# Will this change to a Trainium2 kernel pass its check?

The kernel runs 3 model parts in a row (pythia410, gru, glmedge) on the 8 cores of one Trainium2 chip. It is written with Tile and Bass and kept as a source tree under src/, which a build step joins into one file. The check builds it, runs it in the instruction-level simulator with the race detector on, and compares the outputs with a reference. The source before the change passes.

## The change

~~~diff
--- a/src/common/arena.py
+++ b/src/common/arena.py
@@ -13,6 +13,8 @@
                 raise ValueError(f"{name} and {other} share bytes in one phase")
         self.regions.append((name, at, at + size, life))
         return self.nc.alloc_sbuf_tensor_at(name, [P, *shape[1:]] if shape[0] == P else list(shape), dtype, offset=self.base + at)
+    def at(self, name):
+        return next(lo for other, lo, _, _ in self.regions if other == name)
     def table(self, prefix, rows, at, life=(0, 9)):
         out = {}
         for name, shape, dtype, *own in rows:
--- a/src/glmedge/loads.py
+++ b/src/glmedge/loads.py
@@ -5,14 +5,16 @@
     m.cs_in = [stream.load(m.csb[r:64:2, a:a + 1], i[k].rearrange("o n -> n o"), m.cs_clear)
                for a, k in enumerate(("cos", "sin")) for r in range(2)]
 def keys(m, stream, i, q):
-    src = i["k_past"].rearrange("b o (j s) e -> s (b o) j e", s=P)[:, 4 * q:4 * q + 4]
+    src = i["k_past"].rearrange("b o (s j) e -> s (b o) j e", s=P)[:, 4 * q:4 * q + 4]
     m.kc_in[q] = stream.load(m.kc[:, q % 2], src, m.kc_free[q % 2])
 def values(m, stream, i):
-    src = i["v_past"].rearrange("b o (j s) e -> s (b o) j e", s=P)
+    src = i["v_past"].rearrange("b o (s j) e -> s (b o) j e", s=P)
     m.vc_in = [stream.load(m.vc[:, 12 * a:12 * a + 12], src[:, 12 * a:12 * a + 12]) for a in range(2)]
-def weights(m, stream, i, *free):
-    w = {k: i[k].rearrange("(k p) c -> p k c", p=P) for k in ("w_q", "w_k", "w_v", "w_o")}
-    m.wkv_in = [stream.load(m.wkv[:, :, 0:P], w["w_k"], *free), stream.load(m.wkv[:, :, P:2 * P], w["w_v"])]
-    m.wq_in = [stream.load(m.wq[:, 8 * a:8 * a + 8, :], w["w_q"][:, 8 * a:8 * a + 8, :]) for a in range(2)]
-    m.wo_in = stream.load(m.wo[:], w["w_o"])
+def kv_weights(m, stream, i):
+    m.wkv_in = [stream.load(m.wkv[:, :, a * P:(a + 1) * P], i[k].rearrange("(k p) c -> p k c", p=P)) for a, k in enumerate(("w_k", "w_v"))]
+def q_weights(m, stream, i, *free):
+    src = i["w_q"].rearrange("(k p) c -> p k c", p=P)
+    m.wq_in = [stream.load(m.wq[:, 8 * a:8 * a + 8, :], src[:, 8 * a:8 * a + 8, :], *free) for a in range(2)]
+def out_weights(m, stream, i, *free):
+    m.wo_in = stream.load(m.wo[:], i["w_o"].rearrange("(k p) c -> p k c", p=P), *free)
 
--- a/src/glmedge/plan.py
+++ b/src/glmedge/plan.py
@@ -3,19 +3,18 @@
 from src.glmedge.config import B, G, KT
 BG = B * G
 def early():
-    return [("kT", (P, B, 2, P), BF16), ("vc", (P, B, 2, P), BF16), ("kc", (P, 2, 4, 2, P), BF16), ("csb", (P, 2), BF16),
+    return [("wkv", (P, KT, 256), BF16), ("kT", (P, B, 2, P), BF16), ("vc", (P, B, 2, P), BF16), ("kc", (P, 2, 4, 2, P), BF16), ("csb", (P, 2), BF16),
             ("csf", (P, 2), F32), ("swap", (P, 64, 2), BF16), ("rt", (P, P), BF16), ("sel", (BG, B), BF16), ("one", (P, 1), F32), ("ident32", (P, P), F32),
             ("yg", (P, CORES, 48), BF16), ("y", (P, CORES, B), BF16), ("sqy", (P, CORES, B), BF16), ("h", (P, KT, B), BF16),
-            ("rs", (P, 4, B), F32), ("qkv", (P, 6, B), BF16), ("qT", (P, B, G), BF16), ("kn", (P, B), BF16), ("vn", (B, P), BF16),
+            ("rs", (P, 3, B), F32), ("qkv", (P, 6, B), BF16), ("qT", (P, B, G), BF16), ("kn", (P, B), BF16), ("vn", (B, P), BF16),
             ("pr", (P, B, G), F32), ("sT", (P, 2, BG), F32), ("mx", (BG, 2), F32), ("p", (BG, 257), F32), ("den", (BG, 2), F32),
             ("pb", (BG, 257), BF16), ("pn", (BG, B), BF16), ("pT", (P, 2, BG), BF16), ("pnT", (B, BG), BF16),
             ("mixb", (P, G, B), BF16), ("mixg", (P, CORES, BG), BF16), ("y2T", (P, 2, 48), BF16), ("y2b", (48, 256), BF16)]
-def late():
-    return [("wq", (P, KT, 512), BF16), ("wkv", (P, KT, 256), BF16), ("wo", (P, KT, 256), BF16)]
-def place(arena, at, late_at):
+def place(arena, at):
     t, end = arena.table("e", early(), at)
-    u, _ = arena.table("e", late(), late_at, (5, 9))
-    m = SimpleNamespace(**t, **u)
+    t["wq"] = arena.place("e_wq", (P, KT, 512), BF16, arena.at("p_wqkv"), (4, 9))
+    t["wo"] = arena.place("e_wo", (P, KT, 256), BF16, arena.at("p_wup"), (5, 9))
+    m = SimpleNamespace(**t)
     m.kc_in, m.kc_free = {}, [None] * 2
     return m, end
 
--- a/src/glmedge/project.py
+++ b/src/glmedge/project.py
@@ -16,7 +16,7 @@
     pe.wait(a)
     a = pe.mark(chain(pe, bank.f32(B), [(k.avg[:], m.sqy[:, i, :]) for i in range(CORES)]))
     dve.wait(a)
-    read, m.rs_in = rsqrt(dve, m.rs[:, 3, :], bank.f32(B), EPS, [m.rs[:, i, :] for i in range(3)])
+    read, m.rs_in = rsqrt(dve, m.rs[:, 2, :], bank.f32(B), EPS, [m.rs[:, i, :] for i in range(3)])
     bank.free = (read,)
     yield
 def project(L, m, ring):
@@ -30,7 +30,7 @@
         yield
     a = pe.mark(ins)
     dve.wait(a, m.rs_in)
-    m.qkv_in = dve.mark(dve.eng.tensor_tensor(m.qkv[:], out, m.rs[:, 3, :].unsqueeze(1).to_broadcast([P, 6, B]), op=ALU.mult))
+    m.qkv_in = dve.mark(dve.eng.tensor_tensor(m.qkv[:], out, m.rs[:, 2, :].unsqueeze(1).to_broadcast([P, 6, B]), op=ALU.mult))
     bank.free = (m.qkv_in,)
     yield
 def rotate(L, m, k, ring):
--- a/src/gru/mlp.py
+++ b/src/gru/mlp.py
@@ -32,10 +32,10 @@
     b = pe.mark(chain(pe, bank.f32(n), [(k.avg[:], m.sq[:, i, 0:n]) for i in range(KT)]))
     yield
     dve.wait(b)
-    read, r = rsqrt(dve, m.rs[:, 3, 0:n], bank.f32(n), EPS, [m.rs[:, i, 0:n] for i in range(3)])
+    read, r = rsqrt(dve, m.rs[:, 2, 0:n], bank.f32(n), EPS, [m.rs[:, i, 0:n] for i in range(3)])
     bank.free = (read,)
     dve.wait(r)
-    m.norm_in = dve.mark(dve.eng.tensor_tensor(sq, c, m.rs[:, 3, 0:n].unsqueeze(1).to_broadcast([P, KT, n]), op=ALU.mult))
+    m.norm_in = dve.mark(dve.eng.tensor_tensor(sq, c, m.rs[:, 2, 0:n].unsqueeze(1).to_broadcast([P, KT, n]), op=ALU.mult))
     yield
 def widen(L, m, ring, X, s0, s1):
     pe, act, n = L.pe, L.act, (s1 - s0) * B
--- a/src/gru/plan.py
+++ b/src/gru/plan.py
@@ -7,7 +7,7 @@
             ("wdn", (P, 2 * KT, P), BF16), ("brow", (1, 3, P), BF16), ("h0", (B, 9, P), BF16), ("hT", (P, STEPS + 1, KT, B), BF16),
             ("th", (P, 2 * B), F32), ("mine", (P, 2, B), BF16), *gates, ("bup", (P, 2), F32),
             ("x1", (P, STEPS * B), F32), ("x1b", (P, P), BF16), ("xa", (P, KT, P), BF16), ("cc", (P, KT, P), BF16),
-            ("sq", (P, KT, P), BF16), ("rs", (P, 4, P), F32), ("hid", (P, 2, P), BF16), ("hg", (P, CORES, 2, P), BF16),
+            ("sq", (P, KT, P), BF16), ("rs", (P, 3, P), F32), ("hid", (P, 2, P), BF16), ("hg", (P, CORES, 2, P), BF16),
             ("y1b", (P, P), BF16), ("rows", (P, P), BF16)]
 def place(arena, at):
     t, end = arena.table("g", table(), at)
--- a/src/main.py
+++ b/src/main.py
@@ -29,10 +29,9 @@
         A = Arena(nc, base)
         fixed, at = A.table("k", consts.table() + vector_table(), 0)
         w.k = SimpleNamespace(**fixed)
-        front = at
         w.p, _, at = p_plan.place(A, at)
         w.g, at = g_plan.place(A, at)
-        w.e, at = e_plan.place(A, at, front)
+        w.e, at = e_plan.place(A, at)
         print("arena end", at, "of", SIZE)
         banks = all_banks(nc, stack)
         w.ring, w.g.banks = Ring(banks[0:6]), banks[6:8]
--- a/src/pythia410/ln.py
+++ b/src/pythia410/ln.py
@@ -1,7 +1,7 @@
 from src.common.names import ALU, BF16, P
 from src.common.norms import rsqrt
 from src.common.pe import turn
-from src.pythia410.config import EPS, KT, XR
+from src.pythia410.config import EPS, KT, XR, D
 def ln(L, m, k, ring, c):
     pe, act, dve = L.pe, L.act, L.dve
     e = dve.eng
@@ -25,7 +25,7 @@
         pe.wait(a, k.ready)
         tx = bank.bf16(BF16, KT, P)
         for i in range(KT):
-            ins = turn(pe, tx[:, i, :], m.xh[:, j, i * P:(i + 1) * P], k.ident)
+            ins = turn(pe, tx[:, i, :], m.xh[:, j, i:D:KT], k.ident)
         m.xh_free[j] = b = pe.mark(ins)
         act.wait(b, m.xT_free[c % 2])
         m.xT_in[t] = act.mark(act.eng.copy(m.xT[:, c % 2, :, j * P:(j + 1) * P], tx))
--- a/src/pythia410/loads.py
+++ b/src/pythia410/loads.py
@@ -1,20 +1,20 @@
 from src.common.names import P, bass
 from src.pythia410.config import NT, XR
-def vectors(v, stream, i):
-    for name in ("g_a", "b_a", "g_m", "b_m", "b_up", "b_o", "b_down"):
-        v.load(stream, "p_" + name, i[name][:])
+def vectors(m, stream, i):
+    cols = (("g_a", 0, 8), ("b_a", 8, 8), ("g_m", 16, 8), ("b_m", 24, 8), ("b_up", 32, 4), ("b_o", 36, 1), ("b_down", 37, 1))
+    m.vec_in = [stream.load(m.vecb[:, at:at + n], i[name].rearrange("(p k) -> p k", p=P)) for name, at, n in cols]
 def small(m, stream, i):
     for a, k in enumerate(("b_q", "b_k", "b_v")):
         m.brow_in = stream.load(m.brow[:, a, :], i[k].rearrange("(o p) -> o p", o=1))
         m.brow_ins = getattr(m, "brow_ins", []) + [m.brow_in]
-    m.cs_in = [stream.load(m.cs[:, a], i[k].rearrange("(t p) n -> p t n", p=P)) for a, k in enumerate(("cos", "sin"))]
+    m.csr_in = [stream.load(m.csr[:, a, :], i[k].rearrange("(t p) n -> t (p n)", p=P)) for a, k in enumerate(("cos", "sin"))]
 def x_tile(m, stream, i, t):
     m.x_in[t] = stream.load(m.xin[:, t % XR, :], i["x"][t * P:(t + 1) * P, :], m.x_free.get(t - XR))
 def qkv_weights(m, stream, i):
-    m.wqkv_in = [stream.load(m.wqkv[:, :, a * P:(a + 1) * P], i[k].rearrange("(k p) c -> p k c", p=P)) for a, k in enumerate(("w_q", "w_k", "w_v"))]
+    m.wqkv_in = [stream.load(m.wqkv[:, :, a * P:(a + 1) * P], i[k].rearrange("(p k) c -> p k c", p=P)) for a, k in enumerate(("w_q", "w_k", "w_v"))]
 def up_weights(m, stream, i):
-    m.wup_in = [stream.load(m.wup[:, 4 * a:4 * a + 4, :], i["w_up"].rearrange("(k p) c -> p k c", p=P)[:, 4 * a:4 * a + 4, :]) for a in range(2)]
+    m.wup_in = [stream.load(m.wup[:, 4 * a:4 * a + 4, :], i["w_up"].rearrange("(p k) c -> p k c", p=P)[:, 4 * a:4 * a + 4, :]) for a in range(2)]
 def down_weights(m, stream, i, pid):
-    m.wdn_in = [stream.load(m.wo[:], i["w_o"][:, :]), stream.load(m.wdn[:], i["w_down"].rearrange("(k p) c -> p k c", p=P))]
+    m.wdn_in = [stream.load(m.wo[:], i["w_o"][:, :]), stream.load(m.wdn[:], i["w_down"].rearrange("(p k) c -> p k c", p=P))]
     m.xc_in = stream.load(m.xc[:], i["x"].rearrange("(t p) c -> p t c", p=P)[:, :, bass.ds(pid * P, P)])
 
--- a/src/pythia410/plan.py
+++ b/src/pythia410/plan.py
@@ -2,21 +2,22 @@
 from src.common.names import BF16, CORES, F32, P
 from src.pythia410.config import CH, D, KT, NT, T, XR
 def front():
-    return [("wqkv", (P, KT, 384), BF16), ("xin", (P, XR, D), BF16), ("xh", (P, 2, D), BF16), ("xT", (P, 2, KT, CH), BF16),
+    return [("wqkv", (P, KT, 384), BF16, (0, 3)), ("xin", (P, XR, D), BF16, (0, 3)), ("xh", (P, 2, D), BF16, (0, 3)), ("xT", (P, 2, KT, CH), BF16),
             ("wup", (P, KT, 512), BF16), ("xb", (P, 2, 2, CH), BF16), ("sq", (P, 2, 2, CH), BF16), ("tn", (P, 2, 2, CH), BF16)]
 def back():
     return [("bqkv", (P, 6, 64), F32), ("brow", (1, 3, P), BF16), ("bup", (P, 4), F32), ("bout", (P, 1), F32),
-            ("cs", (P, 2, NT, 8), BF16), ("st", (P, 2, 2, 6), F32), ("mv", (P, 2, 2), F32), ("rs", (P, 2), F32), ("sc", (P, 3, 2), F32),
+            ("vecb", (P, 38), BF16), ("vec", (P, 38), F32), ("cs", (P, 2, 8, NT), BF16), ("st", (P, 2, 2, 6), F32), ("mv", (P, 2, 2), F32), ("rs", (P, 2), F32), ("sc", (P, 3, 2), F32),
             ("fr", (P, 2, 4, 16), F32), ("m4", (P, 2, 4, 4, 8), F32), ("qb", (P, 2, 4, 64), BF16),
             ("wdn", (P, 4, D), BF16), ("wo", (P, D), BF16), ("qk", (66, 4, T), BF16), ("va", (P, NT, 2, 65), BF16),
             ("mx", (P, 2, 2, 4), F32), ("nm", (P, 2, 2), BF16), ("pT", (P, 4, NT, P), BF16), ("rc", (P, 2, 2), F32),
             ("mix", (P, 2, 2, 64), BF16), ("mixT", (P, 2, CH), BF16), ("hid", (P, 2, 4, CH), BF16),
-            ("part", (P, CORES, CH), BF16), ("recv", (P, CORES, CH), BF16), ("a4", (P, 4, CH), F32), ("a2", (P, 2, CH), F32),
+            ("part", (P, CORES, CH), BF16), ("recv", (P, CORES, CH), BF16, (1, 5)), ("a4", (P, 4, CH), F32), ("a2", (P, 2, CH), F32),
             ("xc", (P, NT, P), BF16), ("y0T", (P, CH), BF16), ("odd", (P, 4, P), BF16), ("rowsT", (P, 2, P), BF16),
             ("xg", (P, CORES, 512), BF16)]
 def place(arena, at):
     f, mid = arena.table("p", front(), at, (0, 4))
     b, end = arena.table("p", back(), mid, (0, 5))
+    b["csr"] = arena.place("p_csr", (NT, 2, 1024), BF16, at=arena.at("p_recv"), life=(0, 0))
     m = SimpleNamespace(**f, **b)
     m.x_in, m.x_free, m.xh_free, m.xT_in, m.xT_free = {}, {}, [None] * 2, {}, [None] * 2
     m.qb_free, m.qk_in, m.v_in, m.nm_in, m.nm_free, m.pT_in, m.pT_free = [None] * 2, {}, {}, {}, [None] * 2, {}, [None] * 4
--- a/src/pythia410/prepare.py
+++ b/src/pythia410/prepare.py
@@ -1,6 +1,6 @@
 from src.common.names import ALU, BF16, P
-from src.common.pe import chain
-from src.pythia410.config import KT, T
+from src.common.pe import chain, turn
+from src.pythia410.config import KT, NT, T
 def constants(L, m, k):
     g = L.pool.eng
     a = L.pool.mark(g.memset(m.va[:, :, :, 64:65], 1.0))
@@ -9,33 +9,47 @@
     m.ones_in = L.pool.mark(g.affine_select(m.qk[64:66, 2:4, :], m.qk[64:66, 2:4, :], pattern=[[-1, 2], [0, T]],
                                             compare_op=ALU.is_equal, fill=0.0, base=0, channel_multiplier=1))
     L.pool.wait(m.ones_in)
-def qkv(L, m, v, k, ring):
+def angles(L, m, k, ring):
     pe, dve = L.pe, L.dve
     bank = ring.take(pe)
-    pe.wait(v.ready, *m.wqkv_in, *m.brow_ins)
+    pe.wait(k.ready, *m.csr_in)
+    out = bank.bf16(BF16, 16, NT)
+    for a in range(2):
+        for n in range(8):
+            ins = turn(pe, out[:, 8 * a + n, :], m.csr[:, a, n:1024:8], k.ident)
+    a = pe.mark(ins)
+    dve.wait(a)
+    m.cs_in = dve.mark(dve.eng.tensor_copy(m.cs[:].rearrange("p a n t -> p (a n) t"), out))
+    bank.free = (m.cs_in,)
+def qkv(L, m, k, ring):
+    pe, dve = L.pe, L.dve
+    dve.wait(*m.vec_in)
+    m.vec_ready = dve.mark(dve.eng.tensor_copy(m.vec[:], m.vecb[:]))
+    bank = ring.take(pe)
+    pe.wait(*m.vec_in, *m.wqkv_in, *m.brow_ins)
     out = bank.f32(384)
-    chain(pe, out, [(v.bf16("p_b_a", j).to_broadcast([P, P]), m.wqkv[:, j, :]) for j in range(KT)], last=False)
+    chain(pe, out, [(m.vecb[:, 8 + j:9 + j].to_broadcast([P, P]), m.wqkv[:, j, :]) for j in range(KT)], last=False)
     a = pe.mark(chain(pe, out, [(k.ones[0:1, :], m.brow[:].rearrange("o a p -> o (a p)"))], first=False))
-    dve.wait(a)
+    dve.wait(a, m.vec_ready)
     for j in range(KT):
-        dve.eng.tensor_scalar(m.wqkv[:, j, :], m.wqkv[:, j, :], v.f32("p_g_a", j), None, op0=ALU.mult)
+        dve.eng.tensor_scalar(m.wqkv[:, j, :], m.wqkv[:, j, :], m.vec[:, j:j + 1], None, op0=ALU.mult)
     m.wqkv_ready = dve.mark(dve.eng.tensor_copy(m.bqkv[:].rearrange("p a e -> p (a e)"), out))
     bank.free = (m.wqkv_ready,)
-def up(L, m, v, ring):
+def up(L, m, ring):
     pe, dve = L.pe, L.dve
     bank = ring.take(pe)
-    pe.wait(v.ready, *m.wup_in)
+    pe.wait(*m.wup_in)
     out = bank.f32(4)
     for h in range(4):
-        ins = chain(pe, out[:, h:h + 1], [(m.wup[:, j, h * P:(h + 1) * P], v.bf16("p_b_m", j)) for j in range(KT)])
+        ins = chain(pe, out[:, h:h + 1], [(m.wup[:, j, h:512:4], m.vecb[:, 24 + j:25 + j]) for j in range(KT)])
     a = pe.mark(ins)
     dve.wait(a)
-    b = dve.mark(dve.eng.tensor_tensor(m.bup[:], out, v.f32("p_b_up", 0, 4), op=ALU.add))
-    dve.eng.tensor_tensor(m.bout[:], v.f32("p_b_o"), v.f32("p_b_down"), op=ALU.add)
+    b = dve.mark(dve.eng.tensor_tensor(m.bup[:], out, m.vec[:, 32:36], op=ALU.add))
+    dve.eng.tensor_tensor(m.bout[:], m.vec[:, 36:37], m.vec[:, 37:38], op=ALU.add)
     bank.free = (b,)
     dve.wait(b)
     dve.eng.tensor_scalar(m.bup[:], m.bup[:], 0.5, None, op0=ALU.mult)
     for j in range(KT):
-        ins = dve.eng.tensor_scalar(m.wup[:, j, :], m.wup[:, j, :], v.f32("p_g_m", j), None, op0=ALU.mult)
+        ins = dve.eng.tensor_scalar(m.wup[:, j, :], m.wup[:, j, :], m.vec[:, 16 + j:17 + j], None, op0=ALU.mult)
     m.wup_ready = dve.mark(ins)
 
--- a/src/pythia410/rope.py
+++ b/src/pythia410/rope.py
@@ -2,8 +2,8 @@
 def rope(pool, m, t, j, ready):
     g = pool.eng
     lo, hi = m.fr[:, j, :, 0:8], m.fr[:, j, :, 8:16]
-    cos, sin = (m.cs[:, a, t, :].unsqueeze(1).to_broadcast([P, 4, 8]) for a in (0, 1))
-    pool.wait(ready, *m.cs_in)
+    cos, sin = (m.cs[:, a, :, t].unsqueeze(1).to_broadcast([P, 4, 8]) for a in (0, 1))
+    pool.wait(ready, m.cs_in)
     for a, (u, w) in enumerate(((lo, cos), (hi, sin), (hi, cos), (lo, sin))):
         ins = g.tensor_tensor(m.m4[:, j, a], u, w, op=ALU.mult)
     x = pool.mark(ins)
--- a/src/pythia410/up.py
+++ b/src/pythia410/up.py
@@ -11,7 +11,7 @@
         pe.wait(m.xT_in[2 * c + 1], m.wup_ready)
         for a in range(2):
             h = 2 * hh + a
-            ins = chain(pe, s[:, a, :], [(m.wup[:, i, h * P:(h + 1) * P], m.xT[:, c % 2, i, :]) for i in range(KT)])
+            ins = chain(pe, s[:, a, :], [(m.wup[:, i, h:512:4], m.xT[:, c % 2, i, :]) for i in range(KT)])
             if a == 0:
                 yield
         done = pe.mark(ins)
--- a/src/schedule.py
+++ b/src/schedule.py
@@ -20,7 +20,7 @@
     L, S, Q, k, v, p, g, e = w.L, w.S, w.Q, w.k, w.v, w.p, w.g, w.e
     e_prepare.tables(L, e)
     prepare.constants(L, p, k)
-    loads.vectors(v, Q, w.pi)
+    loads.vectors(p, Q, w.pi)
     g_loads.vectors(v, Q, w.gi, w.pid)
     e_loads.vectors(v, Q, w.ei)
     loads.small(p, Q, w.pi)
@@ -33,9 +33,10 @@
     g_loads.recurrent(g, S, w.gi, w.pid)
     g_loads.mlp(g, S, w.gi)
     e_loads.values(e, S, w.ei)
+    prepare.qkv(L, p, k, w.ring)
+    prepare.angles(L, p, k, w.ring)
     v.turn(L, w.ring.take(L.pe), k.ident, k.ready)
-    prepare.qkv(L, p, v, k, w.ring)
-    prepare.up(L, p, v, w.ring)
+    prepare.up(L, p, w.ring)
     run(g_prepare.state(L, g, k, w.ring), g_prepare.mlp(L, g, v, w.ring), e_prepare.rotation(L, e, k))
 def front(w, c):
     L, p, ring = w.L, w.p, w.ring
@@ -82,7 +83,9 @@
         run(front(w, c), back(w, c), close(w, c))
     run(glm_keys(w))
     p = w.p
-    e_loads.weights(w.e, w.S, w.ei, p.xT_free[0], p.xT_free[1], p.wqkv_done, p.xh_free[0], p.xh_free[1], p.xb_free[0], p.xb_free[1])
+    e_loads.kv_weights(w.e, w.S, w.ei)
+    e_loads.q_weights(w.e, w.S, w.ei, p.wqkv_done, *p.xh_free)
+    e_loads.out_weights(w.e, w.S, w.ei, p.xT_free[0])
     for s in range(8):
         run(gru_step(w, s))
     for n in range(5):
~~~

## Review

The diff moves the glm w_k and w_v weights (wkv) into the early table, places w_q and w_o by the regions p_wqkv and p_wup, and changes layouts of weights, cos and sin. This read is to show in what order the loads and the projections are issued.

~~~text
$ cat -n src/schedule.py | sed -n '1,80p'
1	from src.common.names import BF16, F32, P
2	from src.common.weave import run
3	from src.glmedge import attend as e_attend
4	from src.glmedge import loads as e_loads
5	from src.glmedge import prepare as e_prepare
6	from src.glmedge import project as e_project
7	from src.glmedge.output import output
8	from src.gru import loads as g_loads
9	from src.gru import mlp as g_mlp
10	from src.gru import prepare as g_prepare
11	from src.gru import steps
12	from src.gru.config import GROUPS
13	from src.pythia410 import attend, loads, prepare
14	from src.pythia410.down import down
15	from src.pythia410.ln import ln
16	from src.pythia410.qkv import qkv
17	from src.pythia410.total import total
18	from src.pythia410.up import up
19	def begin(w):
20	    L, S, Q, k, v, p, g, e = w.L, w.S, w.Q, w.k, w.v, w.p, w.g, w.e
21	    e_prepare.tables(L, e)
22	    prepare.constants(L, p, k)
23	    loads.vectors(v, Q, w.pi)
24	    g_loads.vectors(v, Q, w.gi, w.pid)
25	    e_loads.vectors(v, Q, w.ei)
26	    loads.small(p, Q, w.pi)
27	    e_loads.angles(e, Q, w.ei)
28	    for t in range(3):
29	        loads.x_tile(p, S, w.pi, t)
30	    loads.qkv_weights(p, S, w.pi)
31	    loads.up_weights(p, S, w.pi)
32	    loads.down_weights(p, S, w.pi, w.pid)
33	    g_loads.recurrent(g, S, w.gi, w.pid)
34	    g_loads.mlp(g, S, w.gi)
35	    e_loads.values(e, S, w.ei)
36	    v.turn(L, w.ring.take(L.pe), k.ident, k.ready)
37	    prepare.qkv(L, p, v, k, w.ring)
38	    prepare.up(L, p, v, w.ring)
39	    run(g_prepare.state(L, g, k, w.ring), g_prepare.mlp(L, g, v, w.ring), e_prepare.rotation(L, e, k))
40	def front(w, c):
41	    L, p, ring = w.L, w.p, w.ring
42	    for t in range(2 * c, min(2 * c + 2, 10)):
43	        if t not in p.x_in:
44	            loads.x_tile(p, w.S, w.pi, t)
45	    yield from ln(L, p, w.k, ring, c)
46	    yield from qkv(L, p, w.k, ring, c)
47	    yield from up(L, p, ring, c)
48	def back(w, c):
49	    L, p, ring = w.L, w.p, w.ring
50	    for f in (attend.peaks, attend.shift, attend.weights, attend.mix):
51	        for t in (2 * c, 2 * c + 1):
52	            yield from f(L, p, w.k, ring, t)
53	    yield from attend.turn_mix(L, p, w.k, ring, c)
54	    yield from down(L, p, ring, w.X, c)
55	def close(w, c):
56	    yield from total(w.L, w.p, w.k, w.ring, w.X, c, w.y0d)
57	def gru_step(w, s):
58	    yield from steps.drive(w.L, w.g, w.k, w.p.xg, w.p.xg_in, s)
59	    yield from steps.step(w.L, w.g, w.X, s)
60	def gru_rows(w, n):
61	    L, g, ring, (s0, s1) = w.L, w.g, w.ring, GROUPS[n]
62	    yield from g_mlp.project(L, g, w.v, ring, w.X, w.p.odd, s0, s1)
63	    yield from g_mlp.norm(L, g, w.k, ring, s0, s1)
64	    yield from g_mlp.widen(L, g, ring, w.X, s0, s1)
65	    yield from g_mlp.narrow(L, g, w.v, w.k, ring, w.X, w.y1d, w.e.yg[:], s0, s1)
66	def glm_keys(w):
67	    for q in range(6):
68	        e_loads.keys(w.e, w.S, w.ei, q)
69	        yield from e_prepare.keys(w.L, w.e, w.k, w.ring, q)
70	def glm(w):
71	    L, e, k, ring = w.L, w.e, w.k, w.ring
72	    yield from e_project.rms(L, e, w.v, k, ring, w.pid, w.g.yg_in)
73	    yield from e_project.project(L, e, ring)
74	    yield from e_project.rotate(L, e, k, ring)
75	    yield from e_attend.scores(L, e, k, ring)
76	    yield from e_attend.soft(L, e, k, ring)
77	    yield from e_attend.mix(L, e, ring, w.X)
78	    yield from output(L, e, k, ring, w.X, w.pid, w.y2d)
79	def everything(w):
80	    begin(w)
~~~

In begin the loads stand at lines 23 to 35. Hazards named: w_q and w_o over p_wqkv to p_wup, csr over p_recv, vecb waits. The read above did not show how a load is queued. This read is to show what stream.load does with its extra tokens and how its own queue and semaphores order successive loads.

~~~text
$ cat -n src/common/stream.py | sed -n '1,12p'
1	class Stream:
2	    def __init__(self, tc, lane, name, depth):
3	        self.lane, self.k = lane, 0
4	        self.sems = [tc.alloc_semaphore(f"{name}{i}") for i in range(depth)]
5	    def load(self, dst, src, *after):
6	        turn, i = divmod(self.k, len(self.sems))
7	        self.k += 1
8	        self.lane.wait(*after)
9	        if turn:
10	            self.lane.wait((self.sems[i], 16 * turn))
11	        self.lane.eng.dma_start(out=dst, in_=src).then_inc(self.sems[i], 16)
12	        return self.sems[i], 16 * (turn + 1)
~~~

The reads above did not show the entry point. This read is to show the order of placement of the constant, pythia, gru and glm tiles, and the streams S and Q.

~~~text
$ cat -n src/main.py | sed -n '1,49p'
1	from contextlib import ExitStack
2	from types import SimpleNamespace
3	from src import schedule
4	from src.common import consts
5	from src.common.arena import SIZE, Arena
6	from src.common.banks import Ring, all_banks
7	from src.common.exchange import Channel
8	from src.common.lanes import Lanes
9	from src.common.names import BF16, F32, P
10	from src.common.stream import Stream
11	from src.common.vectors import Vectors
12	from src.common.vectors import table as vector_table
13	from src.glmedge import config as e_config
14	from src.glmedge import plan as e_plan
15	from src.gru import config as g_config
16	from src.gru import plan as g_plan
17	from src.pythia410 import config as p_config
18	from src.pythia410 import plan as p_plan
19	CHANNELS = dict(part=2, odd=4, rows=5, state=2, x1=2, hid=2, yg=1, rows1=5, mix=1, y2=1)
20	def input_shard_spec():
21	    return p_config.spec() | g_config.spec() | e_config.spec()
22	def tile_stack_pythia410_gru_glmedge_kernel(tc, ins, outs):
23	    nc = tc.nc
24	    w = SimpleNamespace(pid=nc.partition_id())
25	    w.pi, w.gi, w.ei = ({n.removeprefix(c): a for n, a in ins.items() if n.startswith(c)} for c in (p_config.N, g_config.N, e_config.N))
26	    w.y0d, w.y1d, w.y2d = (nc.dram_tensor(f"y{n}_rows", list(o.shape), BF16) for n, o in enumerate(outs))
27	    base = -(-nc.sbuf_base // 32) * 32
28	    with nc.sbuf_tensor("arena", [P, SIZE // 2], BF16), ExitStack() as stack:
29	        A = Arena(nc, base)
30	        fixed, at = A.table("k", consts.table() + vector_table(), 0)
31	        w.k = SimpleNamespace(**fixed)
32	        front = at
33	        w.p, _, at = p_plan.place(A, at)
34	        w.g, at = g_plan.place(A, at)
35	        w.e, at = e_plan.place(A, at, front)
36	        print("arena end", at, "of", SIZE)
37	        banks = all_banks(nc, stack)
38	        w.ring, w.g.banks = Ring(banks[0:6]), banks[6:8]
39	        with tc.tile_critical(name="all"):
40	            w.L = L = Lanes(tc)
41	            w.S, w.Q = Stream(tc, L.sp, "w", 12), Stream(tc, L.act, "v", 8)
42	            w.X = SimpleNamespace(**{n: Channel(tc, L, n, d) for n, d in CHANNELS.items()})
43	            w.v = Vectors(w.k)
44	            w.k.ready = consts.make(L, w.k)
45	            schedule.everything(w)
46	            for ch in vars(w.X).values():
47	                ch.settle(L.pool)
48	        for o, d in zip(outs, (w.y0d, w.y1d, w.y2d)):
49	            nc.sync.dma_start(out=o[:, :], in_=d[:, :])
~~~

The moved prepare.qkv drops v.ready, yet its chain reads k.ones. This read is to show which engine writes k.ones and what k.ready covers.

~~~text
$ cat -n src/common/consts.py | sed -n '1,14p'
1	from src.common.names import ALU, BF16, FAR, P
2	def table():
3	    return [("ident", (P, P), BF16), ("ones", (P, P), BF16), ("avg", (P, P), BF16), ("mask", (P, 2, P), BF16)]
4	def make(L, k):
5	    pool = L.pool
6	    g = pool.eng
7	    marks = [pool.mark(g.memset(k.ident[:], 0.0)), pool.mark(g.memset(k.mask[:], 0.0))]
8	    g.memset(k.ones[:], 1.0)
9	    g.memset(k.avg[:], 1.0 / 1024)
10	    pool.wait(*marks)
11	    g.affine_select(k.ident[:], k.ident[:], pattern=[[-1, P]], compare_op=ALU.not_equal, fill=1.0, base=0, channel_multiplier=1)
12	    for a, s in ((0, 1), (1, -1)):
13	        ins = g.affine_select(k.mask[:, a, :], k.mask[:, a, :], pattern=[[-s, P]], compare_op=ALU.is_ge, fill=FAR, base=0, channel_multiplier=s)
14	    return pool.mark(ins)
~~~

Pool writes k.ones at line 8, and k.ready marks the last Pool instruction at lines 13 and 14. The new prepare.qkv does not wait for k.ready itself. This read is to show whether v.load waits for Pool, which would order the later brow loads.

~~~text
$ cat -n src/common/vectors.py | sed -n '1,26p'
1	from src.common.names import BF16, F32, P
2	from src.common.pe import turn
3	ROWS = 80
4	def table():
5	    return [("rows", (P, P), BF16), ("col", (P, ROWS), F32), ("colb", (P, ROWS), BF16)]
6	class Vectors:
7	    def __init__(self, t):
8	        self.t, self.at, self.n, self.marks = t, {}, 0, []
9	    def load(self, stream, name, src):
10	        n = src.shape[0] // P
11	        self.marks.append(stream.load(self.t.rows[self.n:self.n + n, :], src.rearrange("(k p) -> k p", p=P)))
12	        self.at[name] = self.n
13	        self.n += n
14	    def turn(self, L, bank, ident, ready):
15	        pe, dve = L.pe, L.dve
16	        pe.wait(ready, *self.marks)
17	        out = bank.bf16(BF16, self.n)
18	        m = pe.mark(turn(pe, out, self.t.rows[0:self.n, :], ident))
19	        dve.wait(m)
20	        dve.mark(dve.eng.tensor_copy(self.t.col[:, 0:self.n], out))
21	        self.ready = dve.mark(dve.eng.tensor_copy(self.t.colb[:, 0:self.n], out))
22	        bank.free = (self.ready,)
23	    def f32(self, name, k=0, n=1):
24	        return self.t.col[:, self.at[name] + k:self.at[name] + k + n]
25	    def bf16(self, name, k=0, n=1):
26	        return self.t.colb[:, self.at[name] + k:self.at[name] + k + n]
~~~

No wait on Pool stands in v.load. So k.ones before k.ready is likely an open race. This read is to show whether ring.take makes PE wait for anything on the first use, which would be the one remaining Pool order before k.ones.

~~~text
$ cat -n src/common/banks.py | sed -n '1,29p'
1	from src.common.names import F32, P
2	class Bank:
3	    def __init__(self, tensor):
4	        self.t, self.free = tensor, ()
5	    def f32(self, *shape):
6	        return self._view(self.t[:, :], shape)
7	    def bf16(self, dtype, *shape):
8	        return self._view(self.t[:, :].bitcast(dtype), shape)
9	    @staticmethod
10	    def _view(ap, shape):
11	        n = 1
12	        for k in shape:
13	            n *= k
14	        ap = ap[:, 0:n]
15	        if len(shape) == 1:
16	            return ap
17	        names = " ".join(f"d{i}" for i in range(len(shape)))
18	        return ap.rearrange(f"p ({names}) -> p {names}", **{f"d{i}": k for i, k in enumerate(shape)})
19	class Ring:
20	    def __init__(self, banks):
21	        self.banks, self.k = banks, 0
22	    def take(self, pe):
23	        bank = self.banks[self.k % len(self.banks)]
24	        self.k += 1
25	        pe.wait(*bank.free)
26	        bank.free = ()
27	        return bank
28	def all_banks(nc, stack):
29	    return [Bank(stack.enter_context(nc.psum_tensor(f"bank{k}", [P, 512], F32))) for k in range(8)]
~~~

ring.take waits for nothing while bank.free is empty, so the first take gives no Pool order. Another hazard is csr in p_recv, which peers write. This read is to show whether a peer's first send into recv waits for the receiver.

~~~text
$ cat -n src/common/exchange.py | sed -n '1,20p'
1	class Channel:
2	    def __init__(self, tc, lanes, name, depth=2):
3	        self.pool, self.depth, self.k = lanes.pool, depth, 0
4	        self.arrive = [tc.alloc_semaphore(f"{name}_arrive{i}") for i in range(depth)]
5	        self.sent = [tc.alloc_semaphore(f"{name}_sent{i}") for i in range(depth)]
6	    def gather(self, dst, src, pattern, *after):
7	        return self._send(dst, src, dict(repeat=pattern), after)
8	    def swap(self, dst, src, pattern, *after):
9	        return self._send(dst, src, dict(rearrange=pattern), after)
10	    def _send(self, dst, src, how, after):
11	        g, (turn, i) = self.pool.eng, divmod(self.k, self.depth)
12	        self.k += 1
13	        self.pool.wait(*after)
14	        ins = g.remote_dma_broadcast_einops(dst, src, remote_sem=self.arrive[i], local_sem=self.sent[i], **how)
15	        return (self.arrive[i], 16 * (turn + 1)), (self.sent[i], g.remote_dma_broadcast_local_sem_inc * (turn + 1))
16	    def settle(self, lane):
17	        inc = self.pool.eng.remote_dma_broadcast_local_sem_inc
18	        for i in range(min(self.k, self.depth)):
19	            turns = (self.k - i - 1) // self.depth + 1
20	            lane.wait((self.sent[i], inc * turns), (self.arrive[i], 16 * turns))
~~~

Channel sends wait for local tokens given by the caller. So k.ones stays open, and csr in recv awaits the writer's tokens. This read is to show which tokens stand before the swap that writes recv.

~~~text
$ cat -n src/pythia410/down.py | sed -n '1,21p'
1	from src.common.names import CORES, P
2	from src.common.pe import chain
3	from src.pythia410.config import CH
4	def down(L, m, ring, X, c):
5	    pe, act, r = L.pe, L.act, c % 2
6	    for dd in range(CORES // 2):
7	        bank = ring.take(pe)
8	        s = bank.f32(2, CH)
9	        pe.wait(m.mixT_in[c], m.hid_in[c], *m.wdn_in)
10	        for a in range(2):
11	            cols = slice((2 * dd + a) * P, (2 * dd + a + 1) * P)
12	            ins = chain(pe, s[:, a, :], [(m.wo[:, cols], m.mixT[:, r, :])] + [(m.wdn[:, i, cols], m.hid[:, r, i, :]) for i in range(4)])
13	            if a == 0:
14	                yield
15	        b = pe.mark(ins)
16	        act.wait(b, m.part_sent)
17	        m.part_in[c] = act.mark(act.eng.copy(m.part[:, 2 * dd:2 * dd + 2, :], s))
18	        bank.free = (m.part_in[c],)
19	        yield
20	    m.mixT_free[r] = m.hid_free[r] = b
21	    m.recv_in[c], m.part_sent = X.part.swap(m.recv[:], m.part[:], "R p S t -> S p R t", m.part_in[c], m.xg_in.get(c - 1))
~~~

down.py 21 sends to recv after part_in and xg_in. The reads so far did not show the constants XR, NT, CH, KT and B that give the tile sizes. This search is to list them in the config files, so that the placements of w_q and w_o can be computed.

~~~text
$ grep -rnE '^(B|G|KT|XR|NT|CH|D|T|KT, |B, |T, |D, |STEPS|[A-Z, ]+) *(=|,)' src
src/main.py:19:CHANNELS = dict(part=2, odd=4, rows=5, state=2, x1=2, hid=2, yg=1, rows1=5, mix=1, y2=1)
src/main.py:29:        A = Arena(nc, base)
src/gru/config.py:2:STEPS, B, KT = 8, 64, 8
src/gru/config.py:3:GROUPS = ((0, 1), (1, 3), (3, 5), (5, 7), (7, 8))
src/gru/config.py:4:EPS = 1e-5
src/gru/config.py:5:N = "gru_"
src/schedule.py:20:    L, S, Q, k, v, p, g, e = w.L, w.S, w.Q, w.k, w.v, w.p, w.g, w.e
src/schedule.py:41:    L, p, ring = w.L, w.p, w.ring
src/schedule.py:49:    L, p, ring = w.L, w.p, w.ring
src/schedule.py:61:    L, g, ring, (s0, s1) = w.L, w.g, w.ring, GROUPS[n]
src/schedule.py:71:    L, e, k, ring = w.L, w.e, w.k, w.ring
src/common/arena.py:3:SIZE = 212800
src/common/names.py:4:ACT, ALU, AX = mybir.ActivationFunctionType, mybir.AluOpType, mybir.AxisListType
src/common/names.py:5:P, CORES = 128, 8
src/common/names.py:6:ALL, QUADS = ("core_a", "core_b", "hbm"), ("core_a", "core_b")
src/common/names.py:7:FAR = -(2.0 ** 99)
src/common/names.py:8:BYTES = {F32: 4, BF16: 2, I32: 4}
src/common/vectors.py:3:ROWS = 80
src/common/norms.py:2:MAGIC = 1597463007
src/pythia410/config.py:2:T, D, KT = 1280, 1024, 8
src/pythia410/config.py:3:NT = T // 128
src/pythia410/config.py:4:CH = 256
src/pythia410/config.py:5:CHUNKS = T // CH
src/pythia410/config.py:6:EPS, SCALE = 1e-5, 0.125
src/pythia410/config.py:7:XR = 3
src/pythia410/config.py:8:N = "pythia410_"
src/pythia410/up.py:5:A = sqrt(2 / pi)
src/build.py:13:SRC = Path(__file__).resolve().parent
src/build.py:14:NAME = (SRC / "NAME").read_text().strip()
src/build.py:15:FUNCS = (ast.FunctionDef, ast.AsyncFunctionDef, ast.Lambda)
src/build.py:16:COMPS = (ast.ListComp, ast.SetComp, ast.DictComp, ast.GeneratorExp)
src/build.py:155:LOADED = {}
src/glmedge/config.py:2:B, G, KT = 24, 4, 16
src/glmedge/config.py:3:EPS, SCALE = 1e-6, 0.088388348
src/glmedge/config.py:4:N = "glmedge_"
src/glmedge/plan.py:4:BG = B * G
~~~

The reads so far did not show where p.wqkv_done is set. This read is to show whether it marks the last PE read of p_wqkv, which the new w_q load over those bytes waits for.

~~~text
$ cat -n src/pythia410/qkv.py | sed -n '1,31p'
1	from src.common.names import ALU, BF16, P
2	from src.common.pe import chain, turn
3	from src.pythia410.config import KT
4	from src.pythia410.rope import rope
5	def qkv(L, m, k, ring, c):
6	    pe, act, dve = L.pe, L.act, L.dve
7	    add = dve.eng.tensor_tensor
8	    for j in range(2):
9	        t = 2 * c + j
10	        bank = ring.take(pe)
11	        pe.wait(m.xT_in[t], m.wqkv_ready)
12	        a = pe.mark(chain(pe, bank.f32(384), [(m.xT[:, c % 2, i, j * P:(j + 1) * P], m.wqkv[:, i, :]) for i in range(KT)]))
13	        m.wqkv_done = a
14	        s = bank.f32(6, 64)
15	        dve.wait(a, m.qb_free[j])
16	        r = dve.mark(add(m.fr[:, j], s[:, 0:4, 0:16], m.bqkv[:, 0:4, 0:16], op=ALU.add))
17	        q = dve.mark(add(m.qb[:, j, :, 16:64], s[:, 0:4, 16:64], m.bqkv[:, 0:4, 16:64], op=ALU.add))
18	        m.v_in[t] = dve.mark(add(m.va[:, t, :, 0:64], s[:, 4:6, :], m.bqkv[:, 4:6, :], op=ALU.add))
19	        bank.free = (m.v_in[t],)
20	        turned = rope(L.pool, m, t, j, r)
21	        yield
22	        bank = ring.take(pe)
23	        pe.wait(q, turned)
24	        tq = bank.bf16(BF16, 4, P)
25	        for i in range(4):
26	            ins = turn(pe, tq[0:64, i, :], m.qb[:, j, i, :], k.ident)
27	        m.qb_free[j] = b = pe.mark(ins)
28	        act.wait(b)
29	        m.qk_in[t] = act.mark(act.eng.copy(m.qk[0:64, :, t * P:(t + 1) * P], tq[0:64]))
30	        bank.free = (m.qk_in[t],)
31	        yield
~~~

This read is to show whether xT_free[0] covers the last PE read of p_wup before w_o overwrites it.

~~~text
$ cat -n src/pythia410/up.py | sed -n '1,36p'
1	from math import pi, sqrt
2	from src.common.names import ACT, ALU, P
3	from src.common.pe import chain
4	from src.pythia410.config import CH, KT
5	A = sqrt(2 / pi)
6	def up(L, m, ring, c):
7	    pe, act, dve = L.pe, L.act, L.dve
8	    for hh in range(2):
9	        bank = ring.take(pe)
10	        s = bank.f32(2, CH)
11	        pe.wait(m.xT_in[2 * c + 1], m.wup_ready)
12	        for a in range(2):
13	            h = 2 * hh + a
14	            ins = chain(pe, s[:, a, :], [(m.wup[:, i, h * P:(h + 1) * P], m.xT[:, c % 2, i, :]) for i in range(KT)])
15	            if a == 0:
16	                yield
17	        done = pe.mark(ins)
18	        if hh == 1:
19	            m.xT_free[c % 2] = done
20	        y, q, t = m.xb[:, hh], m.sq[:, hh], m.tn[:, hh]
21	        act.wait(done, m.xb_free[hh])
22	        for a in range(2):
23	            ins = act.eng.activation(y[:, a, :], s[:, a, :], ACT.Identity, bias=m.bup[:, 2 * hh + a:2 * hh + a + 1], scale=0.5)
24	        e = act.mark(ins)
25	        bank.free = (e,)
26	        dve.wait(e)
27	        x = dve.mark(dve.eng.tensor_tensor(q, y, y, op=ALU.mult))
28	        dve.wait(x)
29	        x = dve.mark(dve.eng.tensor_scalar(q, q, 8 * 0.044715 * A, 2 * A, op0=ALU.mult, op1=ALU.add))
30	        dve.wait(x)
31	        x = dve.mark(dve.eng.tensor_tensor(q, q, y, op=ALU.mult))
32	        act.wait(x)
33	        x = act.mark(act.eng.activation(t, q, ACT.Tanh))
34	        dve.wait(x, m.hid_free[c % 2])
35	        m.xb_free[hh] = m.hid_in[c] = dve.mark(dve.eng.scalar_tensor_tensor(m.hid[:, c % 2, 2 * hh:2 * hh + 2, :], t, 1.0, y, op0=ALU.add, op1=ALU.mult))
36	        yield
~~~

up.py 18 and 19 with CHUNKS 1280/256=5 make chunk 4's PE mark the last xT_free[0]. This read is to show whether xh_free, once waited for, covers the reads of xin.

~~~text
$ cat -n src/pythia410/ln.py | sed -n '1,33p'
1	from src.common.names import ALU, BF16, P
2	from src.common.norms import rsqrt
3	from src.common.pe import turn
4	from src.pythia410.config import EPS, KT, XR
5	def ln(L, m, k, ring, c):
6	    pe, act, dve = L.pe, L.act, L.dve
7	    e = dve.eng
8	    for j in range(2):
9	        x = m.xin[:, (2 * c + j) % XR, :]
10	        dve.wait(m.x_in[2 * c + j])
11	        e.bn_stats(m.st[:, j, 0, :], x[:, 0:512])
12	        a = dve.mark(e.bn_stats(m.st[:, j, 1, :], x[:, 512:1024]))
13	        dve.wait(a)
14	        a = dve.mark(e.bn_aggr(m.mv[:, j, :], m.st[:, j].rearrange("p a s -> p (a s)")))
15	        yield
16	    dve.wait(a)
17	    _, r = rsqrt(dve, m.rs[:], m.mv[:, :, 1], EPS, [m.sc[:, i, :] for i in range(3)])
18	    yield
19	    for j in range(2):
20	        t = 2 * c + j
21	        dve.wait(r, m.xh_free[j])
22	        a = dve.mark(e.tensor_scalar(m.xh[:, j, :], m.xin[:, t % XR, :], m.mv[:, j, 0:1], m.rs[:, j:j + 1], op0=ALU.subtract, op1=ALU.mult))
23	        m.x_free[t] = a
24	        bank = ring.take(pe)
25	        pe.wait(a, k.ready)
26	        tx = bank.bf16(BF16, KT, P)
27	        for i in range(KT):
28	            ins = turn(pe, tx[:, i, :], m.xh[:, j, i * P:(i + 1) * P], k.ident)
29	        m.xh_free[j] = b = pe.mark(ins)
30	        act.wait(b, m.xT_free[c % 2])
31	        m.xT_in[t] = act.mark(act.eng.copy(m.xT[:, c % 2, :, j * P:(j + 1) * P], tx))
32	        bank.free = (m.xT_in[t],)
33	        yield
~~~

ln.py and qkv.py order w_q's bytes. Reads show Pool writing k.ones, no Pool order before the new bias chain, and csr in bytes that peers write. The question now is which failure the check reports first.

## Verdict

1. Order before: v.turn (vectors.py 16) made PE wait for k.ready; prepare.qkv followed and also waited for v.ready. Pool writes k.ones at consts.py 8, covered by the mark at line 14.
2. Now prepare.qkv comes before angles and v.turn, and PE waits for vec_in, wqkv_in and brow_ins. Those loads carry no Pool token; cs_clear belongs to e_loads.angles. ring.take adds no wait on an empty bank.free. The matmul with k.ones[0:1] therefore has no stated order with Pool's memset: likely the first report.
3. csr lies in p_recv. The swap at down.py 21 waits for the sender's part_in and xg_in.get(c - 1), which is None at c = 0, so a peer's first delivery is likely unordered with this core's csr reads.
4. w_q takes 16384 bytes = wqkv 6144 + xin 6144 + xh 4096; wqkv_done and xh_free cover them. w_o takes p_wup's 8192 bytes; xT_free[0] of chunk 4 covers its PE reads (up.py 17 to 19).
5. The race weighs most.

Forecast: data race.

## The check

~~~text
tile_stack_pythia410_gru_glmedge.py: 37 modules, 1156 lines
E   concourse.bass_interp.WorkerRaceCondition: Worker process crashed during simulation: 1 (exit code 1), 2 (exit code 1), 3 (exit code 1), 4 (exit code 1), 5 (exit code 1), 6 (exit code 1), 7 (exit code 1), 8 (exit code 1)
E   Worker 1 raised bass_rust.RaceCondition: Single-core race (core 0)
E   READ(timed_kernel/k_ones_102) without proper synchronization with prior op WRITE(timed_kernel/k_ones_102) which is Pool instruction #7, but this READ is only synchronized with Pool instructions through #4.
E   Prior Instruction I-218 :  PL Memset out=[dt.bfloat16@timed_kernel/k_ones_102_set:[[128, 128], [1, 128]]] mode=Const constant=16256  layer=timed_kernel
E   Current Instruction I-366 :  PE Matmult out=[dt.float32@bank0_set:[[512, 128], [1, 384]]] in=[dt.bfloat16@timed_kernel/p_brow_117_set:[[384, 1], [1, 384]], dt.bfloat16@timed_kernel/k_ones_102_set:[[128, 1], [1, 128]]] start_tensor_calc=False stop_tensor_calc=True tile_size=(32, 128) tile_position=(0, 0)  update:S[lane_pe]++1 layer=timed_kernel
E   Prior WRITE AP: PhysicalAccessPattern(ap=[[128, 128], [1, 128]], offset=0, dtype=dt.bfloat16, dynamic_ap_info=None, memref='timed_kernel/k_ones_102', memsetref='timed_kernel/k_ones_102_set', shape_register=None, bass_ap=None)
E   Current READ AP: PhysicalAccessPattern(ap=[[128, 1], [1, 128]], offset=0, dtype=dt.bfloat16, dynamic_ap_info=None, memref='timed_kernel/k_ones_102', memsetref='timed_kernel/k_ones_102_set', shape_register=None, bass_ap=None)
E   Shadow view of prior WRITE:6
E   Shadow view of current READ:70
E   Prior Instruction Traceback:
E     File "test_sim_stack_pythia410_gru_glmedge.py", line 1161, in test_tile_stack_pythia410_gru_glmedge
E       _rtest()
E     File "test_sim_stack_pythia410_gru_glmedge.py", line 867, in test_tile_stack_pythia410_gru_glmedge
E       _ret = tile_stack_pythia410_gru_glmedge_kernel(tc, ins, outs)
E     File "src/main.py:43, in tile_stack_pythia410_gru_glmedge_kernel
E       w.k.ready = common_consts__make(L, w.k)
E     File "src/common/consts.py:8, in common_consts__make
E       g.memset(k.ones[:], 1.0)
E   Current Instruction Traceback:
E     File "test_sim_stack_pythia410_gru_glmedge.py", line 1161, in test_tile_stack_pythia410_gru_glmedge
E       _rtest()
E     File "test_sim_stack_pythia410_gru_glmedge.py", line 867, in test_tile_stack_pythia410_gru_glmedge
E       _ret = tile_stack_pythia410_gru_glmedge_kernel(tc, ins, outs)
E     File "src/main.py:44, in tile_stack_pythia410_gru_glmedge_kernel
E       schedule__everything(w)
E     File "src/schedule.py:81, in schedule__everything
E       schedule__begin(w)
E     File "src/schedule.py:36, in schedule__begin
E       pythia410_prepare__qkv(L, p, k, w.ring)
E     File "src/pythia410/prepare.py:32, in pythia410_prepare__qkv
E       a = pe.mark(common_pe__chain(pe, out, [(k.ones[0:1, :], m.brow[:].rearrange("o a p -> o (a p)"))], first=False))
E     File "src/common/pe.py:3, in common_pe__chain
E       ins = pe.eng.matmul(out, w, x, start=(first and i == 0), stop=(last and i == len(pairs) - 1))
E   caused by RuntimeError: in instruction I-366: OpDebugInfo(OpDebugInfoData { op_name: None, tensorizer_id: None, filename: Some("tile_stack_pythia410_gru_glmedge.py"), lineno: Some(121), bass_funcname: Some("common_pe__chain"), kernel_name: Some("test_tile_stack_pythia410_gru_glmedge:timed_kernel"), 
E   (The other workers' errors are in this exception's `raised`, and on stderr.)
1 failed
~~~

## Finding the cause

The run answered with a race: the PE matmul with k.ones at prepare.py 32 reads after Pool's memset at consts.py 8 with no order, and Pool is known only through instruction 4. This search is to show the layouts of k_past and v_past in the changed src/.

~~~text
$ grep -rnE 'k_past|v_past|cs_in|csr|p_recv|vec_in' src
src/pythia410/rope.py:6:    pool.wait(ready, m.cs_in)
src/pythia410/plan.py:20:    b["csr"] = arena.place("p_csr", (NT, 2, 1024), BF16, at=arena.at("p_recv"), life=(0, 0))
src/pythia410/prepare.py:15:    pe.wait(k.ready, *m.csr_in)
src/pythia410/prepare.py:19:            ins = turn(pe, out[:, 8 * a + n, :], m.csr[:, a, n:1024:8], k.ident)
src/pythia410/prepare.py:22:    m.cs_in = dve.mark(dve.eng.tensor_copy(m.cs[:].rearrange("p a n t -> p (a n) t"), out))
src/pythia410/prepare.py:23:    bank.free = (m.cs_in,)
src/pythia410/prepare.py:26:    dve.wait(*m.vec_in)
src/pythia410/prepare.py:29:    pe.wait(*m.vec_in, *m.wqkv_in, *m.brow_ins)
src/pythia410/loads.py:5:    m.vec_in = [stream.load(m.vecb[:, at:at + n], i[name].rearrange("(p k) -> p k", p=P)) for name, at, n in cols]
src/pythia410/loads.py:10:    m.csr_in = [stream.load(m.csr[:, a, :], i[k].rearrange("(t p) n -> t (p n)", p=P)) for a, k in enumerate(("cos", "sin"))]
src/glmedge/config.py:7:    return heads | {N + k: ("hbm", QUADS, None, None) for k in ("k_past", "v_past")} | {N + "w_o": (None, ALL)}
src/glmedge/prepare.py:19:    dve.wait(*m.cs_in, m.swap_in, k.ready)
src/glmedge/loads.py:5:    m.cs_in = [stream.load(m.csb[r:64:2, a:a + 1], i[k].rearrange("o n -> n o"), m.cs_clear)
src/glmedge/loads.py:8:    src = i["k_past"].rearrange("b o (s j) e -> s (b o) j e", s=P)[:, 4 * q:4 * q + 4]
src/glmedge/loads.py:11:    src = i["v_past"].rearrange("b o (s j) e -> s (b o) j e", s=P)
~~~

The lines answer it: keys and values are both (s j). The race at prepare.py 32 remains the named fault. The question of this run is whether one wait for k.ready in prepare.qkv cures it, with csr in p_recv still open.

The message names k_ones: the PE matmul of prepare.py 32, called from schedule.py 36, reads it while PE is synchronized with Pool through instruction 4, and the writing memset, consts.py 8, is Pool instruction 7. The mark that covers that memset is returned at consts.py 14 as k.ready. Before the change v.turn stood ahead of prepare.qkv and made PE wait for k.ready at vectors.py 16. The change moves prepare.qkv ahead of angles and v.turn in schedule.py and replaces v.ready by vec_in at prepare.py 29. The waits left there, vec_in, wqkv_in and brow_ins, are DMA tokens whose loads carry no Pool token. The wait for k.ready in angles, prepare.py 15, comes later on PE.

~~~diff
--- a/src/pythia410/prepare.py
+++ b/src/pythia410/prepare.py
@@ -26,7 +26,7 @@
     dve.wait(*m.vec_in)
     m.vec_ready = dve.mark(dve.eng.tensor_copy(m.vec[:], m.vecb[:]))
     bank = ring.take(pe)
-    pe.wait(*m.vec_in, *m.wqkv_in, *m.brow_ins)
+    pe.wait(k.ready, *m.vec_in, *m.wqkv_in, *m.brow_ins)
     out = bank.f32(384)
     chain(pe, out, [(m.vecb[:, 8 + j:9 + j].to_broadcast([P, P]), m.wqkv[:, j, :]) for j in range(KT)], last=False)
     a = pe.mark(chain(pe, out, [(k.ones[0:1, :], m.brow[:].rearrange("o a p -> o (a p)"))], first=False))
~~~

The race on k_ones should go away, because PE waits for the mark after Pool's memset before the bias chain. The check likely passes. The risk that remains is a race on p_recv and p_csr, since no line read orders a peer's first swap after the csr reads.

~~~text
tile_stack_pythia410_gru_glmedge.py: 37 modules, 1156 lines
E   concourse.bass_interp.WorkerRaceCondition: Worker process crashed during simulation: 1 (exit code 1), 2 (exit code 1), 3 (exit code 1), 4 (exit code 1), 5 (exit code 1), 6 (exit code 1), 7 (exit code 1), 8 (exit code 1)
E   Worker 1 raised bass_rust.RaceCondition: Multi-core race on timed_kernel/p_recv_142: prior op issued by core 0, current op issued by core 7 (detected on core 0)
E   WRITE(timed_kernel/p_recv_142) without proper synchronization with prior op READ(timed_kernel/p_csr_150) which is core 0 PE instruction #18, but this WRITE is only synchronized with core 0 PE instructions through #0.
E   Prior Instruction I-389 :  PE Matmult out=[dt.bfloat16@bank1_set+80:[[1024, 128], [1, 10]]] in=[dt.bfloat16@timed_kernel/k_ident_101_set:[[128, 10], [1, 10]], dt.bfloat16@timed_kernel/p_csr_150_set+1024:[[2048, 10], [8, 128]]] start_tensor_calc=True stop_tensor_calc=True is_transpose=True tile_size=(32, 128) tile_position=(0, 0)  layer=timed_kernel
E   Current Instruction I-806 :  PL RemoteDMABroadcastHostgenTriggerAnt out=[dt.bfloat16@timed_kernel/p_recv_142_set:[[2048, 128], [1, 2048]]] in=[dt.bfloat16@timed_kernel/p_part_141_set:[[2048, 128], [1, 2048]]] contiguous_bytes=512 remote_sem=126 remote_sem_name=part_arrive0 local_sem_update=SyncUpdate(sync_type='semaphore', id=128, ant_name='part_sent0', update_mode='sem-add-imm', update_value=16, update_reg=None) src_stride_d=512 src_stride_i=262144 src_stride_j=0 dst_stride_s=512 dst_stride_i=262144 dst_stride_j=0 dim_i=128 dim_j=1 dst_shared=False cce=0 cce_dtype=0 replica_group_size=8 port_peer_only=False  layer=timed_kernel
E   Prior READ AP: PhysicalAccessPattern(ap=[[2048, 10], [8, 128]], offset=1024, dtype=dt.bfloat16, dynamic_ap_info=None, memref='timed_kernel/p_csr_150', memsetref='timed_kernel/p_csr_150_set', shape_register=None, bass_ap=None)
E   Current WRITE AP: PhysicalAccessPattern(ap=[[2048, 128], [1, 256]], offset=1792, dtype=dt.bfloat16, dynamic_ap_info=None, memref='timed_kernel/p_recv_142', memsetref='timed_kernel/p_recv_142_set', shape_register=None, bass_ap=None)
E   Shadow view of prior READ:88
E   Shadow view of current WRITE:570
E   Prior Instruction Traceback:
E     File "test_sim_stack_pythia410_gru_glmedge.py", line 1161, in test_tile_stack_pythia410_gru_glmedge
E       _rtest()
E     File "test_sim_stack_pythia410_gru_glmedge.py", line 867, in test_tile_stack_pythia410_gru_glmedge
E       _ret = tile_stack_pythia410_gru_glmedge_kernel(tc, ins, outs)
E     File "src/main.py:44, in tile_stack_pythia410_gru_glmedge_kernel
E       schedule__everything(w)
E     File "src/schedule.py:81, in schedule__everything
E       schedule__begin(w)
E     File "src/schedule.py:37, in schedule__begin
E       pythia410_prepare__angles(L, p, k, w.ring)
E     File "src/pythia410/prepare.py:19, in pythia410_prepare__angles
E       ins = common_pe__turn(pe, out[:, 8 * a + n, :], m.csr[:, a, n:1024:8], k.ident)
E     File "src/common/pe.py:7, in common_pe__turn
E       return pe.eng.transpose(out, in_, ident[0:n, 0:n])
E   Current Instruction Traceback:
E     File "test_sim_stack_pythia410_gru_glmedge.py", line 1161, in test_tile_stack_pythia410_gru_glmedge
E       _rtest()
E     File "test_sim_stack_pythia410_gru_glmedge.py", line 867, in test_tile_stack_pythia410_gru_glmedge
E       _ret = tile_stack_pythia410_gru_glmedge_kernel(tc, ins, outs)
E     File "src/main.py:44, in tile_stack_pythia410_gru_glmedge_kernel
E       schedule__everything(w)
E     File "src/schedule.py:83, in schedule__everything
E       common_weave__run(schedule__front(w, c), schedule__back(w, c), schedule__close(w, c))
E     File "src/common/weave.py:3, in common_weave__run
E       for _ in s:
E     File "src/schedule.py:55, in schedule__back
E       yield from pythia410_down__down(L, p, ring, w.X, c)
E     File "src/pythia410/down.py:21, in pythia410_down__down
E       m.recv_in[c], m.part_sent = X.part.swap(m.recv[:], m.part[:], "R p S t -> S p R t", m.part_in[c], m.xg_in.get(c - 1))
E     File "src/common/exchange.py:9, in swap
...
E       ins = g.remote_dma_broadcast_einops(dst, src, remote_sem=self.arrive[i], local_sem=self.sent[i], **how)
E     File "concourse/bass.py", line 830, in remote_dma_broadcast_einops
E   (The other workers' errors are in this exception's `raised`, and on stderr.)
1 failed
~~~

The k_ones race is gone, and the run answered the open question with a multi-core race: a peer's swap writes p_recv after the csr reads without order. A tile that no peer writes is looked for. This search is to show who writes and reads p_part, and where csr is placed.

~~~text
$ grep -rnE '\.part\b|part_in|part_sent|"part"|"p_recv"|m\.csr' src
src/pythia410/down.py:16:        act.wait(b, m.part_sent)
src/pythia410/down.py:17:        m.part_in[c] = act.mark(act.eng.copy(m.part[:, 2 * dd:2 * dd + 2, :], s))
src/pythia410/down.py:18:        bank.free = (m.part_in[c],)
src/pythia410/down.py:21:    m.recv_in[c], m.part_sent = X.part.swap(m.recv[:], m.part[:], "R p S t -> S p R t", m.part_in[c], m.xg_in.get(c - 1))
src/pythia410/plan.py:14:            ("part", (P, CORES, CH), BF16), ("recv", (P, CORES, CH), BF16, (1, 5)), ("a4", (P, 4, CH), F32), ("a2", (P, 2, CH), F32),
src/pythia410/plan.py:20:    b["csr"] = arena.place("p_csr", (NT, 2, 1024), BF16, at=arena.at("p_recv"), life=(0, 0))
src/pythia410/plan.py:25:    m.part_in, m.part_sent, m.recv_in, m.y_sent, m.rows_sent, m.xg_in, m.rows_in = {}, None, {}, None, None, {}, {}
src/pythia410/prepare.py:15:    pe.wait(k.ready, *m.csr_in)
src/pythia410/prepare.py:19:            ins = turn(pe, out[:, 8 * a + n, :], m.csr[:, a, n:1024:8], k.ident)
src/pythia410/loads.py:10:    m.csr_in = [stream.load(m.csr[:, a, :], i[k].rearrange("(t p) n -> t (p n)", p=P)) for a, k in enumerate(("cos", "sin"))]
~~~

The list shows one place writing m.part, the ACT copy at down.py 17, after act.wait(b) on a PE mark at line 16; the swap at line 21 only reads it. p_part has the same shape as p_recv. The question of this run is whether csr placed over p_part ends the multi-core race.

The message names p_recv_142 and p_csr_150: on core 0 the write of the swap issued by core 7 at down.py 21 is not ordered after PE instruction 18, the transpose at prepare.py 19 that reads csr. The change set it off at plan.py 20, which puts csr at the bytes of p_recv. The lives (0, 0) and (1, 5) satisfy the arena, but life numbers add no wait. The peer waits for its own part_in and for xg_in.get(c - 1), which is None at c = 0, so nothing tells it that core 0 has read csr; the message says PE instructions through 0. In p_part, the first later writer is the local ACT copy at down.py 17, which waits at line 16 for a PE mark behind the csr transposes.

~~~diff
--- a/src/pythia410/plan.py
+++ b/src/pythia410/plan.py
@@ -11,13 +11,13 @@
             ("wdn", (P, 4, D), BF16), ("wo", (P, D), BF16), ("qk", (66, 4, T), BF16), ("va", (P, NT, 2, 65), BF16),
             ("mx", (P, 2, 2, 4), F32), ("nm", (P, 2, 2), BF16), ("pT", (P, 4, NT, P), BF16), ("rc", (P, 2, 2), F32),
             ("mix", (P, 2, 2, 64), BF16), ("mixT", (P, 2, CH), BF16), ("hid", (P, 2, 4, CH), BF16),
-            ("part", (P, CORES, CH), BF16), ("recv", (P, CORES, CH), BF16, (1, 5)), ("a4", (P, 4, CH), F32), ("a2", (P, 2, CH), F32),
+            ("part", (P, CORES, CH), BF16, (1, 5)), ("recv", (P, CORES, CH), BF16), ("a4", (P, 4, CH), F32), ("a2", (P, 2, CH), F32),
             ("xc", (P, NT, P), BF16), ("y0T", (P, CH), BF16), ("odd", (P, 4, P), BF16), ("rowsT", (P, 2, P), BF16),
             ("xg", (P, CORES, 512), BF16)]
 def place(arena, at):
     f, mid = arena.table("p", front(), at, (0, 4))
     b, end = arena.table("p", back(), mid, (0, 5))
-    b["csr"] = arena.place("p_csr", (NT, 2, 1024), BF16, at=arena.at("p_recv"), life=(0, 0))
+    b["csr"] = arena.place("p_csr", (NT, 2, 1024), BF16, at=arena.at("p_part"), life=(0, 0))
     m = SimpleNamespace(**f, **b)
     m.x_in, m.x_free, m.xh_free, m.xT_in, m.xT_free = {}, {}, [None] * 2, {}, [None] * 2
     m.qb_free, m.qk_in, m.v_in, m.nm_in, m.nm_free, m.pT_in, m.pT_free = [None] * 2, {}, {}, {}, [None] * 2, {}, [None] * 4
~~~

The build should accept the placement, since csr and p_part both take 4096 bytes and their lives do not meet. The race on p_recv and p_csr should go away, because the ACT copies into p_part wait for a later PE mark. The check likely passes.

~~~text
tile_stack_pythia410_gru_glmedge.py: 37 modules, 1156 lines
Relative error of output 0 in the simulator: 3.758e-03
Relative error of output 1 in the simulator: 5.037e-03
Relative error of output 2 in the simulator: 6.010e-03
1 passed
~~~

The fix was run again with one part left out at a time (lines of the changed kernel):
- src/pythia410/plan.py:14: needed; without it: E   ValueError: p_csr and p_part share bytes in one phase
- src/pythia410/plan.py:20: needed; without it: E   ValueError: p_csr and p_recv share bytes in one phase
- src/pythia410/prepare.py:29: needed; without it: E   concourse.bass_interp.WorkerRaceCondition: Worker process crashed during simulation: 1 (exit code 1), 2 (exit code 1), 3 (exit code 1), 4 (exit code 1), 5 (exit code 1), 6 (exit code 1), 7 (exit c

## Why

The change opened two races. In src/schedule.py it put prepare.qkv ahead of v.turn, whose wait for k.ready had held PE behind Pool's memset of k_ones; the first run reported the matmul at prepare.py 32. With k.ready added at line 29, the second run reported another: csr lay in p_recv, and core 7's swap from down.py 21 wrote it unordered after core 0's csr transpose. With csr over p_part, whose ACT copies at down.py 17 wait for a later PE mark, the third run passed; leaving out the k.ready wait brought back a WorkerRaceCondition.

The first try slipped in expecting a pass: the swap's waits did not cover core 0's reads of csr.

In these runs the k.ones matmul raced without a prior PE wait for k.ready and held where, as before the change, one came first.

Read before the verdict: src/schedule.py:1-80, src/common/stream.py:1-12, src/main.py:1-49, src/common/consts.py:1-14, src/common/vectors.py:1-26, src/common/banks.py:1-29, src/common/exchange.py:1-20, src/pythia410/down.py:1-21, src/pythia410/qkv.py:1-31, src/pythia410/up.py:1-36, src/pythia410/ln.py:1-33.
